# Will this change to a Trainium2 kernel pass its check?

The kernel runs 3 model parts in a row (sana, mpt1b, qwenmoe) on the 8 cores of one Trainium2 chip. It is written with Tile and Bass and kept as a source tree under src/, which a build step joins into one file. The check builds it, runs it in the instruction-level simulator with the race detector on, and compares the outputs with a reference. The source before the change passes.

## The change

~~~diff
--- a/src/common/outbox.py
+++ b/src/common/outbox.py
@@ -1,12 +1,12 @@
 from src.common.exchange import arrival, gather_rest, gather_rows
-from src.common.kit import BF, P
-from src.common.pe import flip
+from src.common.kit import P
+from src.common.pe import flip_by_products
 def turn_out(k, m, rows, widths):
-    bank = k.bank[4 + m % 3][:].bitcast(BF)
+    bank = k.bank[4 + m % 3]
     if m >= 3:
         k.nc.tensor.wait_ge(k.free[4 + m % 3], m // 3)
     blocks = [rows[:, P * g : P * g + w] for g, w in enumerate(widths)]
-    flip(k.nc, bank, blocks, k.buf["ident"]).then_inc(k.full[4 + m % 3], 1)
+    flip_by_products(k.nc, bank, blocks, k.buf["ident"]).then_inc(k.full[4 + m % 3], 1)
     return bank
 def post(k, into, main, rest, what, t):
     sem = arrival(k, what, t)
--- a/src/common/pe.py
+++ b/src/common/pe.py
@@ -2,6 +2,11 @@
 def chain(nc, out, pairs, first=True, close=True):
     for i, (lhsT, rhs) in enumerate(pairs):
         last = nc.tensor.matmul(out, lhsT, rhs, start=first and i == 0, stop=close and i == len(pairs) - 1)
+    return last
+def flip_by_products(nc, bank, blocks, ident):
+    for j, block in enumerate(blocks):
+        rows, w = block.shape[0], block.shape[1]
+        last = nc.tensor.matmul(bank[0:w, 128 * j : 128 * j + rows], block, ident[0:rows, 0:rows], start=True, stop=True)
     return last
 def flip(nc, bank, blocks, ident, pitch=128):
     for j, block in enumerate(blocks):
--- a/src/mpt1b/config.py
+++ b/src/mpt1b/config.py
@@ -5,10 +5,10 @@
 HEAD = 128
 SCALE = 0.088388348
 MID = 1024
-QK, V, SCORE, ATTEND, OUT = (28, 30, 34), (29, 33, 39), (31, 35, 42), (37, 40, 45), (44, 47, 48)
+QK, V, SCORE, ATTEND, OUT = (28, 30, 36), (29, 33, 39), (31, 37, 43), (34, 40, 45), (42, 47, 48)
 UP = ((49, 50), (55, 62), (68, 71))
 DOWN = ((51, 52, 53, 54), (63, 66, 67, 70), (72, 73, 75, 76))
-LN_IN, PROBS, F_MID, F_UP = 28, 37, (43, 48, 49), ((54, 55), (56, 59), (62, 63))
+LN_IN, PROBS, F_MID, F_UP = 36, 45, (51, 52, 53), ((54, 55), (56, 59), (62, 63))
 TURN, REDUCE, SIDE_END = 2, 5, 8
 G_A, G_M = 42, 58
 
--- a/src/mpt1b/plan.py
+++ b/src/mpt1b/plan.py
@@ -54,11 +54,12 @@
     return lambda slot: [(slot[:, :, :], source.rearrange("(c p) n -> p c n", p=P))]
 def loads(k):
     i, square, w = k.ins, (CHUNKS, COLS), k.ins["mpt1b_w_up"]
-    first = [(f"m.w{n}", narrow(8 + j), square, _chunks(i[f"mpt1b_w_{n}"][:, :]), None) for j, n in enumerate("qkvo")]
+    places = {"v": (10, None), "o": (11, None), "q": (0, sana.KV + 6), "k": (1, sana.KV + 7)}
+    first = [(f"m.w{n}", narrow(j), square, _chunks(i[f"mpt1b_w_{n}"][:, :]), after) for n, (j, after) in places.items()]
     free = (sana.QUERY + 3, sana.OUT + 3, sana.OUT + 3, sana.UP + 3)
     up = [(f"m.up{j}", narrow(2 + j), (4, MID), _chunks(w[512 * j : 512 * (j + 1), :]), free[j]) for j in range(4)]
     w = i["mpt1b_w_down"]
     free = (sana.DOWN + 3, sana.DOWN + 3, QK[2], QK[2])
-    down = [(f"m.down{j}", narrow(6 + j), (2, DIM), _chunks(w[COLS * j : COLS * (j + 1), :]), free[j]) for j in range(4)]
+    down = [(f"m.down{j}", narrow((6, 7, 0, 1)[j]), (2, DIM), _chunks(w[COLS * j : COLS * (j + 1), :]), free[j]) for j in range(4)]
     return first, up, down
 
--- a/src/qwenmoe/config.py
+++ b/src/qwenmoe/config.py
@@ -7,7 +7,7 @@
 SCALE = 0.088388348
 ROWS = 32
 SUM, QK, V, SCORE, MIX, OUT, ACC_END = 56, 60, 61, 64, 69, 74, 77
-KEYS = (44, 45, 46, 47, 50, 51, 52, 53)
+KEYS = (20, 21, 24, 28, 29, 31, 34, 35)
 RMS, F_QUERY, F_PROBS, F_MIX, FLIP_END = 57, 58, 60, 61, 64
 G_A = 60
 BIAS_PARTS, ANGLE_PARTS = 3, 2
--- a/src/qwenmoe/plan.py
+++ b/src/qwenmoe/plan.py
@@ -2,7 +2,6 @@
 from src.common.stream import TAIL, narrow
 from src.mpt1b import config as mpt
 from src.qwenmoe.config import CHUNKS, COLS, EXTRA, PAST, QK, ROWS, TOKENS, V
-from src.sana import config as sana
 CORE = ("core_a", "core_b", "hbm")
 SHARDS = {
     "qwenmoe_w_q": (None, CORE), "qwenmoe_w_k": (None, CORE), "qwenmoe_w_v": (None, CORE), "qwenmoe_w_o": (None, CORE),
@@ -57,7 +56,7 @@
     return [(f"q.{name}{j}", places[j], (16, 256), _cache(past[8 * j : 8 * j + 8]), after[j]) for j in range(2)]
 def loads(k):
     i, square = k.ins, (CHUNKS, COLS)
-    keys = _cache_loads(k, "k", (narrow(0), narrow(1)), (sana.KV + 6, sana.KV + 7))
+    keys = _cache_loads(k, "k", (narrow(8), narrow(9)), (None, None))
     places = {"q": (("c", 0), None), "k": (("c", 8192), None), "v": (narrow(10), mpt.V[2])}
     first = [(f"q.w{n}", at, square, _chunks(i[f"qwenmoe_w_{n}"][:, :]), after) for n, (at, after) in places.items()]
     values = _cache_loads(k, "v", (("c", 0), ("c", 8192)), (QK, QK))
--- a/src/qwenmoe/rows.py
+++ b/src/qwenmoe/rows.py
@@ -10,6 +10,8 @@
     gather_rows(k, b["q.xr"][:], b["q.xs"][1:ROWS:2, :], arrival(k, "qx", 0))
 def send_parts(k):
     gather_tokens(k, k.buf["q.parts"][:], k.buf["m.part"][1:ROWS:2, 0, :], arrival(k, "qpart", 0))
+def wait_parts(k):
+    k.nc.gpsimd.wait_ge(arrival(k, "qpart", 0), 16)
 def add_up(k):
     nc, b = k.nc, k.buf
     nc.tensor.wait_ge(arrival(k, "qx", 0), 16)
--- a/src/sana/config.py
+++ b/src/sana/config.py
@@ -8,7 +8,7 @@
 BLOCKS = (128, 128, 24)
 DOWN_ORDER = (1, 2, 3, 0)
 KV, QUERY, MIX, OUT, UP, DOWN, ACC_END = 0, 8, 12, 16, 20, 24, 28
-LN_IN, F_QUERY, F_MIX, F_MID, F_UP, FLIP_END = 0, (12, 14, 16, 17), (13, 15, 18, 19), (20, 21, 22, 24), (23, 25, 26, 27), 28
+LN_IN, F_QUERY, F_MIX, F_MID, F_UP, FLIP_END = 0, (12, 14, 16, 17), (13, 15, 18, 19), (22, 23, 25, 27), (26, 30, 32, 33), 36
 STATE, SIDE_END = 1, 2
 G_A, B_A, G_M, B_M = 0, 18, 36, 39
 B_Q, B_K, B_V, B_O, B_UP, B_DOWN, BROW = 0, 288, 576, 864, 1144, 1424, 1704
--- a/src/sana/mix.py
+++ b/src/sana/mix.py
@@ -1,5 +1,4 @@
 from src.common.arena import SIDE
-from src.common.exchange import arrival
 from src.common.kit import ALU, P
 from src.common.outbox import post, turn_out
 from src.sana.config import F_MIX, F_QUERY, GROUPS, MIX, STATE
@@ -37,7 +36,4 @@
     nc.scalar.copy(b["mixR"][:, t, :], bank[0:32, 256:384]).then_inc(k.free[4 + m % 3], 1)
     nc.gpsimd.wait_ge(k.free[4 + m % 3], m // 3 + 1)
     post(k, b["mixT"], b["mixO"], b["mixR"], "mix", t)
-def wait_gathered(k, engine):
-    for t in range(4):
-        engine.wait_ge(arrival(k, "mix", t), 32)
 
--- a/src/sana/project.py
+++ b/src/sana/project.py
@@ -1,7 +1,8 @@
 import concourse.bass as bass
 from src.common import ln_rows
-from src.common.kit import ACT, BF, P
-from src.common.pe import chain, flip
+from src.common.kit import ACT, P
+from src.common.outbox import turn_out
+from src.common.pe import chain
 from src.common.stream import filled
 from src.sana.config import B_K, B_O, B_Q, B_V, BROW_PARTS, COLS, F_QUERY, GROUPS, HEAD_COLS, KV, QUERY
 from src.sana.ln_in import NORM
@@ -57,11 +58,8 @@
 def turn_query(k, t):
     nc, b = k.nc, k.buf
     n, m = QUERY + t, F_QUERY[t]
-    bank = k.bank[4 + m % 3][:].bitcast(BF)
     nc.tensor.wait_ge(k.free[n % 4], n // 4 + 1)
-    nc.tensor.wait_ge(k.free[4 + m % 3], m // 3)
-    blocks = [b["qs"][:, t % 2, P * g : P * g + w] for g, w in GROUPS]
-    flip(nc, bank, blocks, b["ident"]).then_inc(k.full[4 + m % 3], 1)
+    bank = turn_out(k, m, b["qs"][:, t % 2, :], [w for _, w in GROUPS])
     nc.vector.wait_ge(k.full[4 + m % 3], m // 3 + 1)
     cols = slice(P * t, P * (t + 1))
     nc.vector.tensor_copy(b["qT"][:, 0:2, cols], bank[:, 0:256].rearrange("p (g f) -> p g f", g=2))
--- a/src/sana/up.py
+++ b/src/sana/up.py
@@ -26,7 +26,4 @@
     nc.vector.tensor_copy(b["hidR"][0:24, t, :], bank[0:24, 256:384]).then_inc(k.free[4 + m % 3], 1)
     nc.gpsimd.wait_ge(k.free[4 + m % 3], m // 3 + 1)
     post(k, b["hidT"], b["hidO"], b["hidR"], "hid", t)
-def wait_input(k, engine):
-    for t in range(4):
-        engine.wait_ge(arrival(k, "h2", t), 32)
 
--- a/src/schedule.py
+++ b/src/schedule.py
@@ -35,13 +35,9 @@
         stream.place_loads(k, [*first, *m_first, *q_keys, *m_ups, *m_downs, *q_first, *q_last])
         tiles = [f"y0_{t}" for t in range(4)]
         with section(k, "sana", apart=tiles):
-            sana_loads(k, [*first, *m_first])
+            sana_loads(k, [*first, *q_keys, *m_first])
             sana_attention(k)
-            mix.wait_gathered(k, k.nc.sync)
-            stream.issue(k, q_keys[0:1])
             sana_mlp(k)
-            up.wait_input(k, k.nc.sync)
-            stream.issue(k, q_keys[1:2])
             down.gathered(k)
         for t in (1, 2, 3, 0):
             store_rows(k, 0, t, k.buf[tiles[t]])
@@ -122,19 +118,24 @@
     alibi.make(k)
 def sana_mlp(k):
     acts.use(k, acts.GELU)
-    pe.warm(k, 12, 2)
+    keys.turn(k, 0)
+    keys.turn(k, 1)
+    pe.warm(k, 10, 2)
     out.step(k, 0)
     out.step(k, 1)
     ln_mid.root(k, 0)
     out.step(k, 2)
     ln_mid.normalize(k, 0)
+    pe.warm(k, 10, 2)
     ln_mid.turn(k, 0)
     ln_mid.root(k, 1)
     out.step(k, 3)
     ln_mid.normalize(k, 1)
+    pe.warm(k, 10, 2)
     ln_mid.turn(k, 1)
     ln_mid.root(k, 2)
-    pe.warm(k, 12, 2)
+    keys.turn(k, 2)
+    pe.warm(k, 8, 2)
     up.step(k, 0)
     ln_mid.normalize(k, 2)
     ln_mid.turn(k, 2)
@@ -143,23 +144,30 @@
     up.turn(k, 0)
     ln_mid.normalize(k, 3)
     ln_mid.turn(k, 3)
-    pe.warm(k, 16, 2)
+    keys.turn(k, 3)
+    pe.warm(k, 10, 2)
+    keys.turn(k, 4)
     up.step(k, 2)
     up.turn(k, 1)
-    pe.warm(k, 8, 2)
+    keys.turn(k, 5)
     up.step(k, 3)
     up.turn(k, 2)
+    pe.warm(k, 8, 2)
     up.turn(k, 3)
     acts.use(k, acts.LOG_EXP)
-    for i in range(4):
+    pe.warm(k, 8, 2)
+    down.step(k, 0)
+    keys.turn(k, 6)
+    pe.warm(k, 10, 2)
+    keys.turn(k, 7)
+    for i in range(1, 4):
         down.step(k, i)
-        pe.warm(k, 8, 2)
 def mpt_attention(k):
     m_ln_in.measure(k, 0)
     m_ln_in.normalize(k, 0)
+    pe.warm(k, 24, 2)
+    m_ln_in.turn(k, 0)
     pe.warm(k, 20, 2)
-    m_ln_in.turn(k, 0)
-    pe.warm(k, 16, 2)
     for i in range(3):
         qkv.keys(k, i)
         if i < 2:
@@ -169,32 +177,25 @@
             attend.score(k, i - 1)
         if i < 2:
             m_ln_in.turn(k, i + 1)
-        else:
-            attend.mix(k, 0)
         qkv.values(k, i)
         qkv.turn(k, i)
-    attend.mix(k, 1)
-    attend.score(k, 2)
+        if i:
+            attend.mix(k, i - 1)
     m_out.step(k, 0)
     q_rows.send_residual(k)
+    attend.score(k, 2)
+    m_ln_mid.root(k, 0)
     attend.mix(k, 2)
     m_out.step(k, 1)
-    m_ln_mid.root(k, 0)
-    m_out.step(k, 2)
     m_ln_mid.normalize(k, 0)
     m_ln_mid.turn(k, 0)
     m_ln_mid.root(k, 1)
-    for g in range(4):
-        keys.turn(k, g)
+    m_out.step(k, 2)
     m_ln_mid.normalize(k, 1)
     m_ln_mid.turn(k, 1)
     m_ln_mid.root(k, 2)
     m_ln_mid.normalize(k, 2)
     m_ln_mid.turn(k, 2)
-    for g in range(4, 8):
-        keys.turn(k, g)
-    for m in keys.KEYS[5:]:
-        k.nc.gpsimd.wait_ge(k.free[4 + m % 3], m // 3 + 1)
 def mpt_mlp(k):
     acts.use(k, acts.GELU)
     q_project.load(k)
@@ -206,9 +207,10 @@
         m_down.step(k, 0, c)
     m_down.wait_parts(k, 0)
     q_rows.send_parts(k)
-    m_down.scatter(k, 0)
     m_up.step(k, 1, 0)
     q_rows.add_up(k)
+    q_rows.wait_parts(k)
+    m_down.scatter(k, 0)
     q_rows.measure(k)
     m_up.turn(k, 1, 0)
     q_rows.turn(k)
~~~

## Review

The diff moves the calls of keys.turn and the lists of weight loads in src/schedule.py. Question: in what order do the sections and loads run around the hunks of src/schedule.py?

~~~text
$ cat -n src/schedule.py | sed -n '1,80p'
1	from contextlib import ExitStack
2	from src.common import acts, consts, exchange, pe, stream
3	from src.common.arena import open_arena, place
4	from src.common.kit import Kit, P
5	from src.common.section import section
6	from src.mpt1b import alibi, attend, qkv
7	from src.mpt1b import config as mpt
8	from src.mpt1b import down as m_down
9	from src.mpt1b import ln_in as m_ln_in
10	from src.mpt1b import ln_mid as m_ln_mid
11	from src.mpt1b import out as m_out
12	from src.mpt1b import plan as m_plan
13	from src.mpt1b import up as m_up
14	from src.qwenmoe import attend as q_attend
15	from src.qwenmoe import keys
16	from src.qwenmoe import out as q_out
17	from src.qwenmoe import plan as q_plan
18	from src.qwenmoe import project as q_project
19	from src.qwenmoe import rows as q_rows
20	from src.sana import down, ln_in, ln_mid, mix, out, plan, project, state, up
21	SENDS = (1 + 4 * 8) + (3 * 5 + 1) + 4
22	def store_rows(k, out, t, name):
23	    k.nc.sync.dma_start(out=k.outs[out][t * P : (t + 1) * P, :], in_=name.rearrange("p r c -> p (r c)"))
24	def run(tc, ins, outs):
25	    with ExitStack() as stack:
26	        k = Kit(tc, ins, outs)
27	        open_arena(stack, k)
28	        consts.tables(k)
29	        alibi.table(k)
30	        for buffers in (consts.BUFFERS, plan.BUFFERS, m_plan.BUFFERS, m_plan.MLP_BUFFERS, q_plan.EARLY_BUFFERS, q_plan.BUFFERS):
31	            place(k, buffers)
32	        first = plan.loads(k)
33	        m_first, m_ups, m_downs = m_plan.loads(k)
34	        q_keys, q_first, q_last = q_plan.loads(k)
35	        stream.place_loads(k, [*first, *m_first, *q_keys, *m_ups, *m_downs, *q_first, *q_last])
36	        tiles = [f"y0_{t}" for t in range(4)]
37	        with section(k, "sana", apart=tiles):
38	            sana_loads(k, [*first, *m_first])
39	            sana_attention(k)
40	            mix.wait_gathered(k, k.nc.sync)
41	            stream.issue(k, q_keys[0:1])
42	            sana_mlp(k)
43	            up.wait_input(k, k.nc.sync)
44	            stream.issue(k, q_keys[1:2])
45	            down.gathered(k)
46	        for t in (1, 2, 3, 0):
47	            store_rows(k, 0, t, k.buf[tiles[t]])
48	        with section(k, "mpt"):
49	            for i in range(3):
50	                m_ln_in.keep_residual(k, i)
51	            stream.issue(k, [*m_ups, *m_downs[0:2]])
52	            m_ln_in.wait_read(k, k.nc.sync)
53	            stream.issue(k, q_first[0:2])
54	            mpt_attention(k)
55	            m_up.wait_input(k, k.nc.sync)
56	            stream.issue(k, [*m_downs[2:4], *q_first[2:3]])
57	        with section(k, "mlp"):
58	            mpt_mlp(k)
59	        with section(k, "tokens"):
60	            qwen_scores(k, q_last)
61	        store_rows(k, 1, 0, k.buf["m.y1_0"])
62	        with section(k, "decode"):
63	            qwen_mix(k)
64	        for i in (1, 2):
65	            store_rows(k, 1, i, k.buf[f"m.y1_{i}"])
66	        k.nc.sync.dma_start(out=outs[2][:, :], in_=k.buf["q.y2"][:].rearrange("t r c -> t (r c)"))
67	def sana_loads(k, loads):
68	    exchange.open_doors(k)
69	    ln_in.load(k, 0)
70	    ln_in.load(k, 1)
71	    k.core = k.nc.sync.partition_id()
72	    k.head0 = plan.first_column(k.nc.sync, k.core)
73	    stream.issue(k, loads[0:1])
74	    project.load_head_rows(k)
75	    stream.issue(k, loads[1:2])
76	    consts.load(k)
77	    for t in (2, 3):
78	        ln_in.load(k, t)
79	    stream.issue(k, loads[2:3])
80	    out.load(k)
~~~

The diff changes the second item of narrow places and the after counts in the load lists, which src/common/stream.py is imported to serve. Question: what do narrow, place_loads, issue and filled do with a place and an after count?

~~~text
$ grep -rnE '.*' src/common/stream.py
1:from src.common.arena import start_of
2:from src.common.kit import BF, P
3:WIDE, NARROW = 10_368, 8_192
4:TAIL = 12 * NARROW
5:def wide(j):
6:    return ("ring", WIDE * j)
7:def narrow(j):
8:    return ("ring", NARROW * j)
9:def place_loads(k, loads):
10:    for name, (region, offset), shape, _, _ in loads:
11:        k.buf[name] = k.nc.alloc_sbuf_tensor_at(name, [P, *shape], BF, offset=start_of(region) + offset)
12:def filled(k, name):
13:    return k.sem(f"filled.{name}")
14:def issue(k, loads):
15:    sp = k.nc.sync
16:    for name, _, _, parts, after in loads:
17:        if after is not None:
18:            sp.wait_ge(k.full[after % 4], after // 4 + 1)
19:        for slot_part, source in parts(k.buf[name]):
20:            sp.dma_start(out=slot_part, in_=source).then_inc(filled(k, name), 16)
~~~

The diff moves keys.turn into sana_mlp and sets KEYS to eight new counts. Question: which banks, semaphores, tiles and engines does keys.turn use, and does it wait for its loads?

~~~text
$ grep -rnE '.*' src/qwenmoe/keys.py
1:from src.common.kit import BF, P
2:from src.common.pe import flip
3:from src.common.stream import filled
4:from src.qwenmoe.config import KEYS
5:def turn(k, g):
6:    nc = k.nc
7:    m, slot = KEYS[g], f"q.K{g // 4}"
8:    bank = k.bank[4 + m % 3][:].bitcast(BF)
9:    part = k.buf[slot][:, 4 * (g % 4) : 4 * (g % 4) + 4, :].rearrange("p a f -> p (a f)")
10:    nc.tensor.wait_ge(filled(k, slot), 16)
11:    nc.tensor.wait_ge(k.free[4 + m % 3], m // 3)
12:    flip(nc, bank, [part[:, P * j : P * (j + 1)] for j in range(8)], k.buf["ident"]).then_inc(k.full[4 + m % 3], 1)
13:    engine = nc.vector if g % 2 else nc.scalar
14:    engine.wait_ge(k.full[4 + m % 3], m // 3 + 1)
15:    copy = nc.vector.tensor_copy if g % 2 else nc.scalar.copy
16:    copy(part, bank[:, :]).then_inc(k.free[4 + m % 3], 1)
~~~

src/common/stream.py:16-20 shows a load blocking on full[after % 4] only if after is set, and src/qwenmoe/keys.py:10-16 shows a wait of 16 on filled plus an in-place rewrite. Hazards: ring bytes, flip counts, reordered full and free counts, queue order. Question: what order do the lines from sana_loads to the start of mpt_attention give?

~~~text
$ cat -n src/schedule.py | sed -n '80,159p'
80	    out.load(k)
81	    stream.issue(k, loads[3:])
82	    project.load_column_rows(k)
83	    alibi.load(k)
84	def sana_attention(k):
85	    acts.use(k, acts.LOG_EXP)
86	    state.clear(k)
87	    ln_mid.clear(k)
88	    up.clear(k)
89	    ln_in.measure(k, 0)
90	    consts.cast_tables(k)
91	    ln_in.normalize(k, 0)
92	    ln_in.measure(k, 1)
93	    consts.turn_vectors(k)
94	    ln_in.turn(k, 0)
95	    pe.warm(k, 28, 1)
96	    for t in range(4):
97	        project.keys(k, t)
98	        if t < 3:
99	            ln_in.normalize(k, t + 1)
100	            ln_in.turn(k, t + 1)
101	        if t < 2:
102	            ln_in.measure(k, t + 2)
103	        project.values(k, t)
104	    k.nc.gpsimd.wait_ge(k.sem("door"), 16)
105	    project.query(k, 0)
106	    state.gather(k)
107	    project.query(k, 1)
108	    project.turn_query(k, 0)
109	    mix.attend(k, 0)
110	    project.query(k, 2)
111	    mix.turn(k, 0)
112	    project.turn_query(k, 1)
113	    mix.attend(k, 1)
114	    project.query(k, 3)
115	    mix.turn(k, 1)
116	    project.turn_query(k, 2)
117	    mix.attend(k, 2)
118	    project.turn_query(k, 3)
119	    mix.turn(k, 2)
120	    mix.attend(k, 3)
121	    mix.turn(k, 3)
122	    alibi.make(k)
123	def sana_mlp(k):
124	    acts.use(k, acts.GELU)
125	    pe.warm(k, 12, 2)
126	    out.step(k, 0)
127	    out.step(k, 1)
128	    ln_mid.root(k, 0)
129	    out.step(k, 2)
130	    ln_mid.normalize(k, 0)
131	    ln_mid.turn(k, 0)
132	    ln_mid.root(k, 1)
133	    out.step(k, 3)
134	    ln_mid.normalize(k, 1)
135	    ln_mid.turn(k, 1)
136	    ln_mid.root(k, 2)
137	    pe.warm(k, 12, 2)
138	    up.step(k, 0)
139	    ln_mid.normalize(k, 2)
140	    ln_mid.turn(k, 2)
141	    ln_mid.root(k, 3)
142	    up.step(k, 1)
143	    up.turn(k, 0)
144	    ln_mid.normalize(k, 3)
145	    ln_mid.turn(k, 3)
146	    pe.warm(k, 16, 2)
147	    up.step(k, 2)
148	    up.turn(k, 1)
149	    pe.warm(k, 8, 2)
150	    up.step(k, 3)
151	    up.turn(k, 2)
152	    up.turn(k, 3)
153	    acts.use(k, acts.LOG_EXP)
154	    for i in range(4):
155	        down.step(k, i)
156	        pe.warm(k, 8, 2)
157	def mpt_attention(k):
158	    m_ln_in.measure(k, 0)
159	    m_ln_in.normalize(k, 0)
~~~

src/common/stream.py:7-11 place narrow(8) and narrow(9) by byte in the ring, with no check of overlap there. Question: which places, waits and buffers do the plan files under src give?

~~~text
$ grep -rnE 'narrow\(|wide\(|start_of|TAIL|REGION|"ring"|\("c", |\("[a-z]+", [0-9]+\)|after|free = |for j in range|filled\(' src
src/mpt1b/down.py:11:        for j in range(4):
src/mpt1b/down.py:12:            nc.tensor.wait_ge(filled(k, f"m.down{j}"), 16)
src/mpt1b/plan.py:57:    first = [(f"m.w{n}", narrow(8 + j), square, _chunks(i[f"mpt1b_w_{n}"][:, :]), None) for j, n in enumerate("qkvo")]
src/mpt1b/plan.py:58:    free = (sana.QUERY + 3, sana.OUT + 3, sana.OUT + 3, sana.UP + 3)
src/mpt1b/plan.py:59:    up = [(f"m.up{j}", narrow(2 + j), (4, MID), _chunks(w[512 * j : 512 * (j + 1), :]), free[j]) for j in range(4)]
src/mpt1b/plan.py:61:    free = (sana.DOWN + 3, sana.DOWN + 3, QK[2], QK[2])
src/mpt1b/plan.py:62:    down = [(f"m.down{j}", narrow(6 + j), (2, DIM), _chunks(w[COLS * j : COLS * (j + 1), :]), free[j]) for j in range(4)]
src/mpt1b/up.py:11:        for j in range(4):
src/mpt1b/up.py:12:            nc.tensor.wait_ge(filled(k, f"m.up{j}"), 16)
src/mpt1b/up.py:29:    flip(nc, bank, [b["m.hid"][:, g, P * j : P * (j + 1)] for j in range(4)], b["ident"]).then_inc(k.full[4 + m % 3], 1)
src/mpt1b/qkv.py:27:        k.nc.tensor.wait_ge(filled(k, name), 16)
src/mpt1b/out.py:10:    nc.tensor.wait_ge(filled(k, "m.wo"), 16)
src/qwenmoe/project.py:24:            nc.tensor.wait_ge(filled(k, "q.w" + name), 16)
src/qwenmoe/plan.py:2:from src.common.stream import TAIL, narrow
src/qwenmoe/plan.py:13:    "q.xr": ("ring", TAIL, (TOKENS, 8, COLS), BF),
src/qwenmoe/plan.py:14:    "q.xs": ("ring", TAIL + 4096, (ROWS, COLS), BF),
src/qwenmoe/plan.py:19:    "q.sq": ("ring", TAIL, (TOKENS, 2048), BF),
src/qwenmoe/plan.py:20:    "q.h": ("ring", TAIL + 4608, (P, CHUNKS, TOKENS), BF),
src/qwenmoe/plan.py:54:def _cache_loads(k, which, places, after):
src/qwenmoe/plan.py:57:    return [(f"q.{name}{j}", places[j], (16, 256), _cache(past[8 * j : 8 * j + 8]), after[j]) for j in range(2)]
src/qwenmoe/plan.py:60:    keys = _cache_loads(k, "k", (narrow(0), narrow(1)), (sana.KV + 6, sana.KV + 7))
src/qwenmoe/plan.py:61:    places = {"q": (("c", 0), None), "k": (("c", 8192), None), "v": (narrow(10), mpt.V[2])}
src/qwenmoe/plan.py:62:    first = [(f"q.w{n}", at, square, _chunks(i[f"qwenmoe_w_{n}"][:, :]), after) for n, (at, after) in places.items()]
src/qwenmoe/plan.py:63:    values = _cache_loads(k, "v", (("c", 0), ("c", 8192)), (QK, QK))
src/qwenmoe/plan.py:64:    last = [("q.wo", narrow(10), square, _chunks(i["qwenmoe_w_o"][:, :]), V)]
src/qwenmoe/attend.py:67:    for j in range(2):
src/qwenmoe/attend.py:68:        nc.tensor.wait_ge(filled(k, f"q.V{j}"), 16)
src/qwenmoe/out.py:8:    nc.tensor.wait_ge(filled(k, "q.wo"), 16)
src/qwenmoe/keys.py:10:    nc.tensor.wait_ge(filled(k, slot), 16)
src/qwenmoe/keys.py:12:    flip(nc, bank, [part[:, P * j : P * (j + 1)] for j in range(8)], k.buf["ident"]).then_inc(k.full[4 + m % 3], 1)
src/sana/project.py:42:        k.nc.tensor.wait_ge(filled(k, weight), 16 * HEAD_PARTS)
src/sana/plan.py:11:    "x": ("c", 0, (P, TILES, DIM), BF),
src/sana/plan.py:16:    **{f"y0_{t}": ("c", 4480 * t, (P, 8, COLS), BF) for t in range(TILES)},
src/sana/plan.py:78:        ("sana.wk", wide(0), heads, _heads(k, i["sana_w_k"]), None),
src/sana/plan.py:79:        ("sana.wv", wide(1), heads, _heads(k, i["sana_w_v"]), None),
src/sana/plan.py:80:        ("sana.wq", wide(2), heads, _heads(k, i["sana_w_q"]), None),
src/sana/plan.py:81:        ("sana.wo", wide(3), cols, _by_core(i["sana_w_o"], HEAD_COLS), None),
src/sana/plan.py:82:        ("sana.wup", wide(4), cols, _by_core(i["sana_w_mup"], COLS), None),
src/sana/plan.py:83:        ("sana.wdown", wide(5), cols, _by_core(i["sana_w_mdown"], COLS), None),
src/sana/dense.py:7:    nc.tensor.wait_ge(filled(k, weight), 16 * parts)
(61 lines in all)
~~~

The hunk of src/mpt1b/config.py renumbers QK, SCORE, ATTEND and OUT and leaves V as it was, and src/mpt1b/qkv is named in the imports of src/schedule.py:6. Question: which banks and counts do keys, values and turn of qkv wait for and release?

~~~text
$ cat -n src/mpt1b/qkv.py | sed -n '1,70p'
1	from src.common import ln_rows
2	from src.common.arena import SIDE
3	from src.common.kit import BF, P
4	from src.common.pe import chain, flip
5	from src.common.stream import filled
6	from src.mpt1b.config import CHUNKS, COLS, QK, TURN, V
7	from src.mpt1b.ln_in import NORM
8	def keys(k, i):
9	    nc, b, n = k.nc, k.buf, QK[i]
10	    ln_rows.wait_turned(k, NORM, i)
11	    nc.tensor.wait_ge(k.free[n % 4], n // 4)
12	    for g, name in enumerate(("m.wq", "m.wk")):
13	        last = _product(k, i, n, slice(COLS * g, COLS * (g + 1)), name)
14	    last.then_inc(k.full[n % 4], 1)
15	    if i >= 2:
16	        nc.scalar.wait_ge(k.full[SIDE], TURN + i - 1)
17	    nc.scalar.wait_ge(k.full[n % 4], n // 4 + 1)
18	    nc.scalar.copy(b["m.qk"][:, i % 2, :], k.bank[n % 4][:, :]).then_inc(k.free[n % 4], 1)
19	def values(k, i):
20	    nc, n = k.nc, V[i]
21	    nc.tensor.wait_ge(k.free[n % 4], n // 4)
22	    _product(k, i, n, slice(0, COLS), "m.wv").then_inc(k.full[n % 4], 1)
23	    nc.vector.wait_ge(k.full[n % 4], n // 4 + 1)
24	    nc.vector.tensor_copy(k.buf["m.v"][:, i, :], k.bank[n % 4][:, 0:COLS]).then_inc(k.free[n % 4], 1)
25	def _product(k, i, n, cols, name):
26	    if i == 0:
27	        k.nc.tensor.wait_ge(filled(k, name), 16)
28	    pairs = [(k.buf["m.h"][:, i, c, :], k.buf[name][:, c, :]) for c in range(CHUNKS)]
29	    return chain(k.nc, k.bank[n % 4][:, cols], pairs)
30	def turn(k, i):
31	    nc, b = k.nc, k.buf
32	    n = QK[i]
33	    nc.tensor.wait_ge(k.free[n % 4], n // 4 + 1)
34	    nc.tensor.wait_ge(k.free[SIDE], TURN + i)
35	    bank = k.bank[SIDE][:].bitcast(BF)
36	    flip(nc, bank, [b["m.qk"][:, i % 2, P * g : P * (g + 1)] for g in range(4)], b["ident"]).then_inc(k.full[SIDE], 1)
37	    nc.vector.wait_ge(k.full[SIDE], TURN + i + 1)
38	    out = b["m.qkT"][:, :, P * i : P * (i + 1)]
39	    nc.vector.tensor_copy(out, bank[:, 0:512].rearrange("p (g f) -> p g f", g=4)).then_inc(k.free[SIDE], 1)
~~~

src/sana/plan.py:78-83 with src/common/stream.py:3-4 end the sana ring below narrow(8) at 65536. src/schedule.py:81 issues the loads that carry the new waits on sync; on which queue the loads of :82-83 stand is open. Question: do project.keys or values need load_column_rows, and what are the KV counts and GROUPS reads?

~~~text
$ cat -n src/sana/project.py | sed -n '8,73p'
8	from src.sana.plan import HEAD_PARTS
9	def load_head_rows(k):
10	    row, at = k.buf["brow"], 0
11	    for name in ("sana_b_q", "sana_b_k", "sana_b_v"):
12	        source = k.ins[name][bass.ds(k.head0, HEAD_COLS)].unsqueeze(0)
13	        k.nc.sync.dma_start(out=row[0:1, at : at + HEAD_COLS], in_=source).then_inc(k.sem("brow"), 16)
14	        at += HEAD_COLS
15	def load_column_rows(k):
16	    row, at = k.buf["brow"], B_O
17	    for name in ("sana_b_o", "sana_b_mup", "sana_b_mdown"):
18	        k.nc.scalar.dma_start(out=row[0:1, at : at + COLS], in_=k.ins[name][:].unsqueeze(0)).then_inc(k.sem("brow"), 16)
19	        at += COLS
20	def _pairs(k, t, weight, bias):
21	    h, w, b = k.buf["h"], k.buf[weight], k.buf
22	    pairs = [(h[:, t, c, :], w[:, c, :]) for c in range(17)]
23	    pairs.append((h[0:64, t, 17, :], w[0:64, 17, :]))
24	    pairs.append((b["ones"][0:1, :], b["brow"][0:1, bias : bias + HEAD_COLS]))
25	    return pairs
26	def keys(k, t):
27	    nc, n = k.nc, KV + 2 * t
28	    ln_rows.wait_turned(k, NORM, t)
29	    if t == 0:
30	        nc.tensor.wait_ge(k.sem("brow"), 16 * BROW_PARTS)
31	        nc.tensor.wait_ge(k.sem("const"), 2)
32	    acc = _product(k, n, t, "sana.wk", B_K)
33	    nc.scalar.wait_ge(k.full[n % 4], n // 4 + 1)
34	    nc.scalar.activation(k.buf["kt"][:, t, :], acc, ACT.Relu).then_inc(k.free[n % 4], 1)
35	def values(k, t):
36	    nc, n = k.nc, KV + 2 * t + 1
37	    acc = _product(k, n, t, "sana.wv", B_V)
38	    nc.vector.wait_ge(k.full[n % 4], n // 4 + 1)
39	    nc.vector.tensor_copy(k.buf["vt"][:, t, :], acc).then_inc(k.free[n % 4], 1)
40	def _product(k, n, t, weight, bias):
41	    if t == 0:
42	        k.nc.tensor.wait_ge(filled(k, weight), 16 * HEAD_PARTS)
43	    if n >= 4:
44	        k.nc.tensor.wait_ge(k.free[n % 4], n // 4)
45	    acc = k.bank[n % 4][:, 0:HEAD_COLS]
46	    chain(k.nc, acc, _pairs(k, t, weight, bias)).then_inc(k.full[n % 4], 1)
47	    return acc
48	def query(k, t):
49	    nc, b = k.nc, k.buf
50	    n = QUERY + t
51	    acc = _product(k, n, t, "sana.wq", B_Q)
52	    if t >= 2:
53	        m = F_QUERY[t - 2]
54	        nc.scalar.wait_ge(k.full[4 + m % 3], m // 3 + 1)
55	    nc.scalar.wait_ge(k.full[n % 4], n // 4 + 1)
56	    nc.scalar.activation(b["qs"][:, t % 2, :], acc, ACT.Relu).then_inc(k.free[n % 4], 1)
57	def turn_query(k, t):
58	    nc, b = k.nc, k.buf
59	    n, m = QUERY + t, F_QUERY[t]
60	    bank = k.bank[4 + m % 3][:].bitcast(BF)
61	    nc.tensor.wait_ge(k.free[n % 4], n // 4 + 1)
62	    nc.tensor.wait_ge(k.free[4 + m % 3], m // 3)
63	    blocks = [b["qs"][:, t % 2, P * g : P * g + w] for g, w in GROUPS]
64	    flip(nc, bank, blocks, b["ident"]).then_inc(k.full[4 + m % 3], 1)
65	    nc.vector.wait_ge(k.full[4 + m % 3], m // 3 + 1)
66	    cols = slice(P * t, P * (t + 1))
67	    nc.vector.tensor_copy(b["qT"][:, 0:2, cols], bank[:, 0:256].rearrange("p (g f) -> p g f", g=2))
68	    nc.vector.tensor_copy(b["qT"][0:32, 2, cols], bank[0:32, 256:384]).then_inc(k.free[4 + m % 3], 1)
~~~

src/mpt1b/qkv.py:8-24 releases each bank by n%4 and n//4, so the renumbering must follow the new order of score and mix. The calls of attend.score and attend.mix in src/schedule.py are moved by the diff. Question: which banks, tiles and counts do score and mix use?

~~~text
$ cat -n src/mpt1b/attend.py | sed -n '1,80p'
1	from src.common.arena import SIDE
2	from src.common.exchange import arrival, gather_rows
3	from src.common.kit import ACT, ALU, AX, BF, P
4	from src.common.pe import chain, flip
5	from src.mpt1b.config import ATTEND, HEAD, PROBS, SCALE, SCORE, TURN
6	def score(k, i):
7	    nc, b = k.nc, k.buf
8	    v, a, width = k.sem("soft_v"), k.sem("soft_a"), P * (i + 1)
9	    nc.tensor.wait_ge(k.free[SIDE], TURN + i + 1)
10	    for h in range(2):
11	        n = SCORE[i] + h
12	        nc.tensor.wait_ge(k.free[n % 4], n // 4)
13	        q, keys = b["m.qkT"][:, h, P * i : P * (i + 1)], b["m.qkT"][:, 2 + h, 0:width]
14	        nc.tensor.matmul(k.bank[n % 4][:, 0:width], q, keys, start=True, stop=True).then_inc(k.full[n % 4], 1)
15	    for h in range(2):
16	        n, j = SCORE[i] + h, 2 * i + h
17	        s, p = b["m.s"][:, h, 0:width], b["m.p"][:, h, 0:width]
18	        top, total, inv = (b[x][:, j : j + 1] for x in ("m.max", "m.sum", "m.inv"))
19	        if j == 0:
20	            nc.vector.wait_ge(k.sem("alibi"), 3)
21	        nc.vector.wait_ge(k.full[n % 4], n // 4 + 1)
22	        bias = b["m.alibi"][:, h, 384 - width : 384]
23	        nc.vector.scalar_tensor_tensor(s, k.bank[n % 4][:, 0:width], SCALE, bias, ALU.mult, ALU.add).then_inc(k.free[n % 4], 1)
24	        nc.vector.wait_ge(k.free[n % 4], n // 4 + 1)
25	        nc.vector.tensor_reduce(top, s, AX.X, ALU.max, negate=True).then_inc(v, 1)
26	        nc.scalar.wait_ge(v, 3 * j + 1)
27	        if i:
28	            m = PROBS + j - 2
29	            nc.scalar.wait_ge(k.full[4 + m % 3], m // 3 + 1)
30	        nc.scalar.activation(p, s, ACT.Exp, bias=top, accum_out=total).then_inc(a, 1)
31	        nc.vector.wait_ge(a, j + 1)
32	        nc.vector.reciprocal(inv, total).then_inc(v, 1)
33	        nc.vector.wait_ge(v, 3 * j + 2)
34	        nc.vector.tensor_scalar(p, p, inv, None, ALU.mult).then_inc(v, 1)
35	def mix(k, i):
36	    nc, b = k.nc, k.buf
37	    width = P * (i + 1)
38	    for h in range(2):
39	        j = 2 * i + h
40	        m, n = PROBS + j, ATTEND[i] + h
41	        bank = k.bank[4 + m % 3][:].bitcast(BF)
42	        nc.tensor.wait_ge(k.sem("soft_v"), 3 * j + 3)
43	        nc.tensor.wait_ge(k.free[4 + m % 3], m // 3)
44	        flip(nc, bank, [b["m.p"][:, h, P * r : P * (r + 1)] for r in range(i + 1)], b["ident"]).then_inc(k.full[4 + m % 3], 1)
45	        nc.scalar.wait_ge(k.full[4 + m % 3], m // 3 + 1)
46	        if i:
47	            before = ATTEND[i - 1] + h
48	            nc.scalar.wait_ge(k.full[before % 4], before // 4 + 1)
49	        nc.scalar.copy(b["m.pT"][:, h, 0:width], bank[:, 0:width]).then_inc(k.free[4 + m % 3], 1)
50	    for h in range(2):
51	        m, n = PROBS + 2 * i + h, ATTEND[i] + h
52	        nc.tensor.wait_ge(k.free[4 + m % 3], m // 3 + 1)
53	        nc.tensor.wait_ge(k.free[n % 4], n // 4)
54	        acc = k.bank[n % 4][:, 0:P]
55	        pairs = [(b["m.v"][:, r, HEAD * h : HEAD * (h + 1)], b["m.pT"][:, h, P * r : P * (r + 1)]) for r in range(i + 1)]
56	        chain(nc, acc, pairs).then_inc(k.full[n % 4], 1)
57	        nc.vector.wait_ge(k.full[n % 4], n // 4 + 1)
58	        nc.vector.tensor_copy(b["m.mixO"][:, i, HEAD * h : HEAD * (h + 1)], acc).then_inc(k.free[n % 4], 1)
59	    for n in (ATTEND[i], ATTEND[i] + 1):
60	        nc.gpsimd.wait_ge(k.free[n % 4], n // 4 + 1)
61	    gather_rows(k, k.buf["m.mixT"][:, i].rearrange("p (r g) f -> p r (g f)", g=2), b["m.mixO"][:, i, :], arrival(k, "mmix", i))
~~~

The diff drops the bitcast to BF from the bank of turn_out, adds wait_parts and delays scatter. Question: who calls turn_out, and where in src do the qpart, m.part, q.K, GROUPS, LN_IN and PROBS names stand?

~~~text
$ grep -rnE 'turn_out\(|qpart|m\.part"|q\.parts|q\.K|^GROUPS|LN_IN|PROBS\b|def scatter|def load_column_rows|FLIP_END' src
src/mpt1b/down.py:20:    out = b["m.part"][:, i, cols]
src/mpt1b/down.py:28:def scatter(k, i):
src/mpt1b/down.py:31:    scatter_columns(k, k.buf["m.got"][:, i % 2], k.buf["m.part"][:, i, :], arrival(k, "mpart", i))
src/mpt1b/config.py:11:LN_IN, PROBS, F_MID, F_UP = 28, 37, (43, 48, 49), ((54, 55), (56, 59), (62, 63))
src/mpt1b/plan.py:44:    "m.part": ("b", 0, (P, TILES, DIM), BF),
src/mpt1b/ln_in.py:4:from src.mpt1b.config import COLS, DIM, G_A, LN_IN
src/mpt1b/ln_in.py:7:NORM = ln_rows.RowNorm("mln", 512, 0, LN_IN, (FIRST, OTHER, OTHER), DIM, G_A, None)
src/mpt1b/ln_in.py:18:        for m in range(LN_IN + 3 * (i - 2), LN_IN + 3 * (i - 1)):
src/mpt1b/attend.py:5:from src.mpt1b.config import ATTEND, HEAD, PROBS, SCALE, SCORE, TURN
src/mpt1b/attend.py:28:            m = PROBS + j - 2
src/mpt1b/attend.py:40:        m, n = PROBS + j, ATTEND[i] + h
src/mpt1b/attend.py:51:        m, n = PROBS + 2 * i + h, ATTEND[i] + h
src/qwenmoe/config.py:11:RMS, F_QUERY, F_PROBS, F_MIX, FLIP_END = 57, 58, 60, 61, 64
src/qwenmoe/rows.py:12:    gather_tokens(k, k.buf["q.parts"][:], k.buf["m.part"][1:ROWS:2, 0, :], arrival(k, "qpart", 0))
src/qwenmoe/rows.py:16:    nc.tensor.wait_ge(arrival(k, "qpart", 0), 16)
src/qwenmoe/rows.py:22:        nc.tensor.matmul(acc, b["pick"][:], b["q.parts"][:, cols], start=True, stop=False)
src/qwenmoe/plan.py:17:    "q.parts": ("b", 12288, (P, 2048), BF),
src/qwenmoe/attend.py:5:from src.qwenmoe.config import COLS, F_MIX, F_PROBS, F_QUERY, HEAD, KEYS, MIX, PAST, SCALE, SCORE, TOKENS, V
src/qwenmoe/attend.py:25:        pairs = [(b["q.qm"][:, h, s, :], b[f"q.K{s // 8}"][:, 2 * (s % 8) + h, :]) for s in range(TOKENS)]
src/qwenmoe/attend.py:54:    nc, b, m = k.nc, k.buf, F_PROBS
src/qwenmoe/attend.py:65:    nc, b, m, n = k.nc, k.buf, F_PROBS, MIX
src/qwenmoe/keys.py:7:    m, slot = KEYS[g], f"q.K{g // 4}"
src/sana/mix.py:34:    bank = turn_out(k, m, b["ms"][:, t % 2, :], (128, 128, 32))
src/sana/config.py:7:GROUPS = ((0, 128), (1, 128), (2, 32))
src/sana/config.py:11:LN_IN, F_QUERY, F_MIX, F_MID, F_UP, FLIP_END = 0, (12, 14, 16, 17), (13, 15, 18, 19), (20, 21, 22, 24), (23, 25, 26, 27), 28
src/sana/project.py:15:def load_column_rows(k):
src/sana/ln_in.py:4:from src.sana.config import B_A, DIM, G_A, LN_IN
src/sana/ln_in.py:7:NORM = ln_rows.RowNorm("ln", 448, 0, LN_IN, (FIRST, OTHER, OTHER, OTHER), DIM, G_A, B_A)
src/sana/up.py:23:    bank = turn_out(k, m, b["hs"][:, t % 2, :], BLOCKS)
src/common/exchange.py:16:def scatter_columns(k, dst, src, sem):
src/common/ln_cols.py:43:    bank = turn_out(k, m, z[:, i % 2, :], s.blocks)
src/common/outbox.py:4:def turn_out(k, m, rows, widths):
~~~

src/sana/project.py:18 puts column rows on scalar, so those do not queue on sync; :27-46 make n 6 and 7 the last readers of wk and wv; attend.py:9-61 fits the new counts. Question: which bytes do m.mixT, m.pT, m.part and their neighbours occupy in src/mpt1b/plan.py?

~~~text
$ cat -n src/mpt1b/plan.py | sed -n '1,66p'
1	from src.common.kit import BF, F32, P
2	from src.common.stream import narrow
3	from src.mpt1b.config import CHUNKS, COLS, DIM, MID, QK, TILES
4	from src.sana import config as sana
5	CORE = ("core_a", "core_b", "hbm")
6	SHARDS = {
7	    "mpt1b_w_q": (None, CORE), "mpt1b_w_k": (None, CORE), "mpt1b_w_v": (None, CORE), "mpt1b_w_o": (None, CORE),
8	    "mpt1b_g_m": (CORE,), "mpt1b_w_up": (None, CORE), "mpt1b_w_down": (CORE, None), "mpt1b_slope": (CORE,),
9	}
10	BUFFERS = {
11	    "m.h": ("a", 0, (P, TILES, CHUNKS, P), BF),
12	    "m.mixT": ("b", 4608, (P, TILES, CHUNKS, P), BF),
13	    "m.h2T": ("a", 0, (P, TILES, CHUNKS, P), BF),
14	    "m.res": ("keep", 4832, (P, TILES, COLS), BF),
15	    "m.x1": ("keep", 7072, (P, TILES, COLS), F32),
16	    "m.alibi": ("keep", 13120, (P, 2, 384), F32),
17	    "m.slope": ("keep", 16192, (P, 2), BF),
18	    "m.neg": ("keep", 17472, (P, 2), F32),
19	    "mmidst": ("keep", 16224, (P, TILES, 1, 6), F32),
20	    "mmidgot": ("keep", 16320, (P, TILES, 8, 6), F32),
21	    "mlnst": ("keep", 16896, (P, TILES, 4, 6), F32),
22	    "mlnmv": ("keep", 17184, (P, TILES, 2), F32),
23	    "mlntmp": ("keep", 17216, (P, TILES), F32),
24	    "mlnr": ("keep", 17248, (P, TILES), F32),
25	    "mmidmv": ("keep", 17280, (P, TILES, 2), F32),
26	    "mmidtmp": ("keep", 17312, (P, TILES), F32),
27	    "mmidr": ("keep", 17344, (P, TILES), F32),
28	    "m.max": ("keep", 17376, (P, 6), F32),
29	    "m.sum": ("keep", 17408, (P, 6), F32),
30	    "m.inv": ("keep", 17440, (P, 6), F32),
31	    "m.qkT": ("work", 0, (P, 4, TILES * P), BF),
32	    "m.v": ("work", 3072, (P, TILES, COLS), BF),
33	    "m.s": ("work", 4608, (P, 2, 384), F32),
34	    "m.p": ("work", 7680, (P, 2, 384), BF),
35	    "m.pT": ("work", 9216, (P, 2, 384), BF),
36	    "m.mixO": ("work", 10976, (P, TILES, COLS), BF),
37	    "m.zs": ("work", 14048, (P, 2, COLS), BF),
38	    "m.h2O": ("work", 15200, (P, TILES, COLS), BF),
39	    "m.z": ("work", 24736, (P, 2, DIM), BF),
40	    "m.gap": ("work", 24736, (P, 2, 384), F32),
41	    "m.qk": ("work", 32928, (P, 2, 512), BF),
42	}
43	MLP_BUFFERS = {
44	    "m.part": ("b", 0, (P, TILES, DIM), BF),
45	    "m.got": ("work", 24736, (P, 2, 8, COLS), BF),
46	    "m.y1_0": ("a", 0, (P, 8, COLS), BF),
47	    "m.y1_1": ("a", 4096, (P, 8, COLS), BF),
48	    "m.ys": ("work", 12512, (P, TILES, COLS), BF),
49	    "m.hid": ("work", 32928, (P, 2, 512), BF),
50	    "m.hidT": ("work", 16736, (P, TILES, 8, P), BF),
51	    "m.y1_2": ("a", 8192, (P, 8, COLS), BF),
52	}
53	def _chunks(source):
54	    return lambda slot: [(slot[:, :, :], source.rearrange("(c p) n -> p c n", p=P))]
55	def loads(k):
56	    i, square, w = k.ins, (CHUNKS, COLS), k.ins["mpt1b_w_up"]
57	    first = [(f"m.w{n}", narrow(8 + j), square, _chunks(i[f"mpt1b_w_{n}"][:, :]), None) for j, n in enumerate("qkvo")]
58	    free = (sana.QUERY + 3, sana.OUT + 3, sana.OUT + 3, sana.UP + 3)
59	    up = [(f"m.up{j}", narrow(2 + j), (4, MID), _chunks(w[512 * j : 512 * (j + 1), :]), free[j]) for j in range(4)]
60	    w = i["mpt1b_w_down"]
61	    free = (sana.DOWN + 3, sana.DOWN + 3, QK[2], QK[2])
62	    down = [(f"m.down{j}", narrow(6 + j), (2, DIM), _chunks(w[COLS * j : COLS * (j + 1), :]), free[j]) for j in range(4)]
63	    return first, up, down
~~~

src/mpt1b/attend.py:59-61 gathers on gpsimd right after mix, and the diff puts mix(0) before keys(2) and moves scatter behind a wait. Question: how do arrival, gather_rows, gather_tokens and scatter_columns share semaphores, queues and counts?

~~~text
$ cat -n src/common/exchange.py | sed -n '1,75p'
1	from src.common.kit import CORES
2	GROUP = [list(range(CORES))]
3	ARRIVED = 16
4	def arrival(k, what, t):
5	    return k.sem(f"got.{what}{t}")
6	def open_doors(k):
7	    k.nc.gpsimd.remote_sem_update_broadcast(k.sem("door"), k.sem("sent"), bir_kernel_barrier=GROUP)
8	def _send(k, dst, src, sem, **pattern):
9	    return k.nc.gpsimd.remote_dma_broadcast_einops(dst, src, remote_sem=sem, local_sem=k.sem("sent"), **pattern)
10	def gather_rows(k, dst, src, sem):
11	    _send(k, dst, src, sem, repeat="R p f -> S p R f")
12	def gather_rest(k, dst, src, sem):
13	    _send(k, dst, src, sem, repeat="R (h p) f -> S (R p) h f", sizes=dict(h=2))
14	def gather_tokens(k, dst, src, sem):
15	    _send(k, dst, src, sem, repeat="R p f -> S (R p) f")
16	def scatter_columns(k, dst, src, sem):
17	    _send(k, dst, src, sem, rearrange="R p (S f) -> S p R f")
18	def return_credit(k, name):
19	    k.nc.gpsimd.remote_sem_update_broadcast(k.sem(name), k.sem("sent"))
~~~

src/mpt1b/plan.py:11-13 show m.h2T over m.h, and :44 shows m.part in b; exchange.py:4-18 give each arrival its own name on gpsimd. Open: other readers of KEYS and of turn_out's banks. Question: where do those stand in src?

~~~text
$ grep -rnE 'KEYS|SIDE_END|def warm|bank\[0:|bank\[:, 0:256|[^_.]flip\(|BF\b.*bitcast|qwenmoe.*sana\.|wait_gathered|up\.wait_input|gpsimd\.wait_ge|def section|barrier' src
src/mpt1b/down.py:27:        k.nc.gpsimd.wait_ge(k.free[n % 4], n // 4 + 1)
src/mpt1b/down.py:30:        k.nc.gpsimd.wait_ge(k.sem("m.credit"), 16)
src/mpt1b/down.py:40:    nc.gpsimd.wait_ge(k.free[SIDE], REDUCE + i + 1)
src/mpt1b/config.py:12:TURN, REDUCE, SIDE_END = 2, 5, 8
src/mpt1b/up.py:29:    flip(nc, bank, [b["m.hid"][:, g, P * j : P * (j + 1)] for j in range(4)], b["ident"]).then_inc(k.full[4 + m % 3], 1)
src/mpt1b/attend.py:44:        flip(nc, bank, [b["m.p"][:, h, P * r : P * (r + 1)] for r in range(i + 1)], b["ident"]).then_inc(k.full[4 + m % 3], 1)
src/mpt1b/attend.py:60:        nc.gpsimd.wait_ge(k.free[n % 4], n // 4 + 1)
src/mpt1b/qkv.py:36:    flip(nc, bank, [b["m.qk"][:, i % 2, P * g : P * (g + 1)] for g in range(4)], b["ident"]).then_inc(k.full[SIDE], 1)
src/qwenmoe/config.py:10:KEYS = (44, 45, 46, 47, 50, 51, 52, 53)
src/qwenmoe/rows.py:9:    nc.gpsimd.wait_ge(k.sem("q.xs"), 1)
src/qwenmoe/rows.py:34:    nc.gpsimd.wait_ge(k.sem("rms_v"), 1)
src/qwenmoe/rows.py:43:    flip(nc, bank, blocks, b["ident"], pitch=TOKENS).then_inc(k.full[4 + m % 3], 1)
src/qwenmoe/attend.py:5:from src.qwenmoe.config import COLS, F_MIX, F_PROBS, F_QUERY, HEAD, KEYS, MIX, PAST, SCALE, SCORE, TOKENS, V
src/qwenmoe/attend.py:12:    flip(nc, bank, blocks, b["ident"], pitch=TOKENS).then_inc(k.full[4 + m % 3], 1)
src/qwenmoe/attend.py:20:    for m in KEYS[5:]:
src/qwenmoe/attend.py:59:    flip(nc, bank, blocks, b["ident"], pitch=TOKENS).then_inc(k.full[4 + m % 3], 1)
src/qwenmoe/attend.py:89:    flip(nc, bank, [b["q.mx"][:, HEAD * h : HEAD * (h + 1)] for h in range(2)], b["ident"], pitch=TOKENS).then_inc(k.full[4 + m % 3], 1)
src/qwenmoe/attend.py:92:    nc.gpsimd.wait_ge(k.free[4 + m % 3], m // 3 + 1)
src/qwenmoe/out.py:17:    nc.gpsimd.wait_ge(k.free[n % 4], n // 4 + 1)
src/qwenmoe/keys.py:4:from src.qwenmoe.config import KEYS
src/qwenmoe/keys.py:7:    m, slot = KEYS[g], f"q.K{g // 4}"
src/qwenmoe/keys.py:12:    flip(nc, bank, [part[:, P * j : P * (j + 1)] for j in range(8)], k.buf["ident"]).then_inc(k.full[4 + m % 3], 1)
src/sana/down.py:13:    nc.gpsimd.wait_ge(k.free[n % 4], n // 4 + 1)
src/sana/mix.py:36:    nc.scalar.copy(b["mixO"][:, t, :], bank[:, 0:256])
src/sana/mix.py:37:    nc.scalar.copy(b["mixR"][:, t, :], bank[0:32, 256:384]).then_inc(k.free[4 + m % 3], 1)
src/sana/mix.py:38:    nc.gpsimd.wait_ge(k.free[4 + m % 3], m // 3 + 1)
src/sana/mix.py:40:def wait_gathered(k, engine):
src/sana/config.py:12:STATE, SIDE_END = 1, 2
src/sana/project.py:64:    flip(nc, bank, blocks, b["ident"]).then_inc(k.full[4 + m % 3], 1)
src/sana/project.py:67:    nc.vector.tensor_copy(b["qT"][:, 0:2, cols], bank[:, 0:256].rearrange("p (g f) -> p g f", g=2))
src/sana/project.py:68:    nc.vector.tensor_copy(b["qT"][0:32, 2, cols], bank[0:32, 256:384]).then_inc(k.free[4 + m % 3], 1)
src/sana/state.py:13:        for out, right in ((bank[0:w, 129 * g : 129 * g + w], None), (bank[0:w, 129 * g + 128 : 129 * g + 129], b["ones"][:, 0:1])):
src/sana/state.py:21:        state, ksum = bank[0:w, 129 * g : 129 * g + w], bank[0:w, 129 * g + 128 : 129 * g + 129]
src/sana/up.py:25:    nc.vector.tensor_copy(b["hidO"][:, t, :], bank[:, 0:256])
src/sana/up.py:26:    nc.vector.tensor_copy(b["hidR"][0:24, t, :], bank[0:24, 256:384]).then_inc(k.free[4 + m % 3], 1)
src/sana/up.py:27:    nc.gpsimd.wait_ge(k.free[4 + m % 3], m // 3 + 1)
src/schedule.py:40:            mix.wait_gathered(k, k.nc.sync)
src/schedule.py:43:            up.wait_input(k, k.nc.sync)
src/schedule.py:55:            m_up.wait_input(k, k.nc.sync)
src/schedule.py:104:    k.nc.gpsimd.wait_ge(k.sem("door"), 16)
(59 lines in all)
~~~

The grep showed KEYS read again at src/qwenmoe/attend.py:20, and the reads of the transposed banks in sana's mix, up and turn_query limited to columns 0:256, plus rows 0:24 or 0:32 of the third block. It did not show warm, the ln_cols body or the qwen readers of buffer b, which stay open. Question for the run: do the new ring places, the flip counts and the delayed scatter hold?

## Verdict

1. Ring: K0 and K1 move to bytes 65536-81920. The sana ring ends at 6*10368=62208 (src/sana/plan.py:78-83), so no wait is needed. m.wq and m.wk take 0-16384 after counts 6 and 7, the last products with wk and wv (src/sana/project.py:27-46). m.down2 and m.down3 follow QK[2], whose full increment comes after both products (src/mpt1b/qkv.py:12-14).
2. Sync queue: the new waits stand behind the sana weights and the keys; column rows use scalar (project.py:18), so the KV products likely do not depend on anything behind them.
3. Flip counts: KEYS 20, 21, 24, 28, 29, 31, 34, 35 interleave with F_MID and F_UP in call order; LN_IN 36-44, PROBS 45-50 and F_MID 51-53 follow. Each flip of keys.py:11 waits for m//3.
4. Accumulators: QK, V, SCORE, ATTEND and OUT count 28-48 in the new call order; attend.py:27-48 keeps the waits on m.p and m.pT.
5. Products into F32 banks: three blocks at pitch 128 fit 512 columns; the reads stop at 24 or 32 rows, as wide as the last block.
6. scatter waits later for qpart, which is sent before it on gpsimd, so that wait likely ends. Qwen users of buffer b, warm and ln_cols were not read: open.
7. The heaviest risk, the ring together with the counts, comes out ordered.

Forecast: passes.

## The check

~~~text
tile_stack_sana_mpt1b_qwenmoe.py: 42 modules, 1619 lines
Relative error of output 0 in the simulator: 2.831e-03
Relative error of output 1 in the simulator: 4.248e-03
Relative error of output 2 in the simulator: 5.190e-03
1 passed
~~~

## What the pass rests on

The check passed with all three outputs near the reference, so the ring places, the flip counts and the delayed scatter held in this run; it does not say which guard carries that. Question: does the wait of m.wq on sana.KV + 6 guard bytes 0-8192 of the ring, which sana.wk also holds?

The load of m.wq writes ring bytes 0-8192, inside sana.wk at 0-10368. The wait on full[2], count 2, holds sync until product KV + 6, the last one to read sana.wk, is done. The load of m.wk waits later in the queue and so does not guard m.wq. Without the wait, the load of m.wq is issued right after m.wo, while tensor may still read sana.wk, and the race detector should report a write with no order against those reads or against the load of sana.wk.

~~~diff
--- a/src/mpt1b/plan.py
+++ b/src/mpt1b/plan.py
@@ -54,7 +54,7 @@
     return lambda slot: [(slot[:, :, :], source.rearrange("(c p) n -> p c n", p=P))]
 def loads(k):
     i, square, w = k.ins, (CHUNKS, COLS), k.ins["mpt1b_w_up"]
-    places = {"v": (10, None), "o": (11, None), "q": (0, sana.KV + 6), "k": (1, sana.KV + 7)}
+    places = {"v": (10, None), "o": (11, None), "q": (0, None), "k": (1, sana.KV + 7)}
     first = [(f"m.w{n}", narrow(j), square, _chunks(i[f"mpt1b_w_{n}"][:, :]), after) for n, (j, after) in places.items()]
     free = (sana.QUERY + 3, sana.OUT + 3, sana.OUT + 3, sana.UP + 3)
     up = [(f"m.up{j}", narrow(2 + j), (4, MID), _chunks(w[512 * j : 512 * (j + 1), :]), free[j]) for j in range(4)]
~~~

Data race: the run should stop with RaceCondition on ring bytes shared by m.wq and sana.wk, between the unguarded load of m.wq and a load or product that touches sana.wk. The build should succeed.

~~~text
tile_stack_sana_mpt1b_qwenmoe.py: 42 modules, 1619 lines
E   concourse.bass_interp.WorkerRaceCondition: Worker process crashed during simulation: 1 (exit code 1), 2 (exit code 1), 3 (exit code 1), 4 (exit code 1), 5 (exit code 1), 6 (exit code 1), 7 (exit code 1), 8 (exit code 1)
E   Worker 1 raised bass_rust.RaceCondition: Single-core race (core 0)
E   WRITE(timed_kernel/m.wq_222) without proper synchronization with prior op READ(timed_kernel/sana.wk_214) which is PE instruction #216, but this WRITE is only synchronized with PE instructions through #0. The current op is SDMA packets on HWDGE queue of SP (qSPDynamicHW) engines 0,1,2,3,4,5,6,7,8,9,10,11,12,13,14,15 (#50 on engine 0).
E   Prior Instruction I-738 :  PE Matmult wait:S[free2]>=1 out=[dt.float32@bank2_set:[[512, 128], [1, 288]]] in=[dt.bfloat16@timed_kernel/sana.wk_214_set:[[5184, 128], [1, 288]], dt.bfloat16@timed_kernel/h_104_set+6912:[[9216, 128], [1, 128]]] start_tensor_calc=True stop_tensor_calc=False tile_size=(128, 128) tile_position=(0, 0)  layer=timed_kernel
E   Current Instruction I-315 :  SP DMACopy out=[dt.bfloat16@timed_kernel/m.wq_222_set:[[4096, 128], [256, 16], [1, 256]]] in=[dt.bfloat16@mpt1b_w_q_set:[[1024, 32], [32768, 16], [1, 1024]]] queue=qSPDynamicHW mode=Copy oob_is_err=True cce_op=AluOpType.bypass single_packet=False dst_dge_shape=(262144, 4, 512, 16, 1048576, 32, 0, 1) ant_dge_precooked=False  update:S[filled.m.wq]+=16 layer=timed_kernel
E   Prior READ AP: PhysicalAccessPattern(ap=[[5184, 128], [1, 288]], offset=0, dtype=dt.bfloat16, dynamic_ap_info=None, memref='timed_kernel/sana.wk_214', memsetref='timed_kernel/sana.wk_214_set', shape_register=None, bass_ap=None)
E   Current WRITE AP: PhysicalAccessPattern(ap=[[16384, 32], [256, 16], [4096, 4], [1, 256]], offset=0, dtype=dt.bfloat16, dynamic_ap_info=None, memref='timed_kernel/m.wq_222', memsetref='timed_kernel/m.wq_222_set', shape_register=None, bass_ap=None)
E   Shadow view of prior READ:179
E   Shadow view of current WRITE:492
E   Prior Instruction Traceback:
E     File "test_sim_stack_sana_mpt1b_qwenmoe.py", line 1161, in test_tile_stack_sana_mpt1b_qwenmoe
E       _rtest()
E     File "test_sim_stack_sana_mpt1b_qwenmoe.py", line 867, in test_tile_stack_sana_mpt1b_qwenmoe
E       _ret = tile_stack_sana_mpt1b_qwenmoe_kernel(tc, ins, outs)
E     File "src/main.py:8, in tile_stack_sana_mpt1b_qwenmoe_kernel
E       schedule__run(tc, ins, outs)
E     File "src/schedule.py:39, in schedule__run
E       schedule__sana_attention(k)
E     File "src/schedule.py:93, in schedule__sana_attention
E       sana_project__keys(k, t)
E     File "src/sana/project.py:33, in sana_project__keys
E       acc = sana_project___product(k, n, t, "sana.wk", sana_config__B_K)
E     File "src/sana/project.py:47, in sana_project___product
E       common_pe__chain(k.nc, acc, sana_project___pairs(k, t, weight, bias)).then_inc(k.full[n % 4], 1)
E     File "src/common/pe.py:4, in common_pe__chain
E       last = nc.tensor.matmul(out, lhsT, rhs, start=first and i == 0, stop=close and i == len(pairs) - 1)
E   Current Instruction Traceback:
E     File "test_sim_stack_sana_mpt1b_qwenmoe.py", line 1161, in test_tile_stack_sana_mpt1b_qwenmoe
E       _rtest()
E     File "test_sim_stack_sana_mpt1b_qwenmoe.py", line 867, in test_tile_stack_sana_mpt1b_qwenmoe
E       _ret = tile_stack_sana_mpt1b_qwenmoe_kernel(tc, ins, outs)
E     File "src/main.py:8, in tile_stack_sana_mpt1b_qwenmoe_kernel
E       schedule__run(tc, ins, outs)
E     File "src/schedule.py:38, in schedule__run
E       schedule__sana_loads(k, [*first, *q_keys, *m_first])
E     File "src/schedule.py:77, in schedule__sana_loads
E       common_stream__issue(k, loads[3:])
E     File "src/common/stream.py:20, in common_stream__issue
E       sp.dma_start(out=slot_part, in_=source).then_inc(common_stream__filled(k, name), 16)
E   caused by RuntimeError: in instruction I-315: OpDebugInfo(OpDebugInfoData { op_name: None, tensorizer_id: None, filename: Some("tile_stack_sana_mpt1b_qwenmoe.py"), lineno: Some(98), bass_funcname: Some("common_stream__issue"), kernel_name: Some("test_tile_stack_sana_mpt1b_qwenmoe:timed_kernel"), 
E   (The other workers' errors are in this exception's `raised`, and on stderr.)
1 failed
~~~

## Why

In src/mpt1b/plan.py the change places m.wq at ring byte 0, over sana.wk, and gives its load a wait on sana.KV + 6. src/common/stream.py turns that into a sync wait for full[2] to reach 2, which the fourth product with sana.wk supplies. The changed kernel passed. With that one wait set to None, worker 1 raised RaceCondition: the DMA write of m.wq against a matmul's read of sana.wk into bank 2. The runs do not isolate the wait of m.wk, the renumbered flip and accumulator counts, the move of q.K0 and q.K1, the products in turn_out, or the delayed scatter.

In these runs, the load placed at ring byte 0 over sana.wk, q.K0 before the change and m.wq after it, held with its sync wait on KV + 6, and m.wq failed without it.

Read before the verdict: src/schedule.py:1-80, src/schedule.py:80-159, src/mpt1b/qkv.py:1-70, src/sana/project.py:8-73, src/mpt1b/attend.py:1-80, src/mpt1b/plan.py:1-66, src/common/exchange.py:1-75.
